# Will this change to a Trainium2 kernel pass its check?

The kernel runs 3 model parts in a row (gptneo, difft, gpt2xl) on the 8 cores of one Trainium2 chip. It is written with Tile and Bass and kept as a source tree under src/, which a build step joins into one file. The check builds it, runs it in the instruction-level simulator with the race detector on, and compares the outputs with a reference. The source before the change passes.

## The change

~~~diff
--- /dev/null
+++ b/src/common/chunks.py
@@ -0,0 +1,24 @@
+PARTS = {2048: ((12, 0), (4, 1536)), 1536: ((12, 0),), 1600: ((16, 0),)}
+def pieces(width, chunks):
+    out, at = [], 0
+    for n, first in PARTS[width]:
+        lo, hi = max(at, chunks.start), min(at + n, chunks.stop)
+        if lo < hi:
+            out.append((lo, hi, at, n, first))
+        at += n
+    return out
+def columns(rows, width, chunks):
+    p = width // sum(n for n, _ in PARTS[width])
+    for lo, hi, at, n, first in pieces(width, chunks):
+        yield lo, hi, rows[:, first : first + n * p].rearrange("t (p c) -> t c p", c=n)[:, lo - at : hi - at, :]
+def chunk(rows, width, c):
+    return next(columns(rows, width, range(c, c + 1)))[2][:, 0, :]
+def matrix(dst, src, width):
+    p = width // sum(n for n, _ in PARTS[width])
+    return [
+        (dst[:, lo:hi, :], src[first : first + n * p, :].rearrange("(p c) n -> p c n", c=n)) for lo, hi, _, n, first in pieces(width, range(0, 99))
+    ]
+def vector(dst, src, width):
+    p = width // sum(n for n, _ in PARTS[width])
+    return [(dst[:, lo:hi], src[first : first + n * p].rearrange("(p c) -> p c", c=n)) for lo, hi, _, n, first in pieces(width, range(0, 99))]
+
--- a/src/common/consts.py
+++ b/src/common/consts.py
@@ -41,31 +41,39 @@
     dve.tensor_copy(out=m.cb[:], in_=m.cst[:]).then_inc(s.cst_v, 1)
     for eng in (k.pe, k.act, k.pool):
         eng.wait_ge(s.cst_v, 2)
-    columns(k, 0, m.vrow0[:], [J["g_a"], J["b_a"]], m.vc1[:, :32])
+    for v in ("g_a", "b_a"):
+        landed(dve, k, J[v])
+    dve.tensor_copy(out=m.vc1[:, :32], in_=m.vb1[:, :32]).then_inc(s.cst_v, 1)
     for eng in (k.act, dve):
         eng.wait_ge(s.cst_v, 3)
 def vectors(k, at, n, i):
-    m = k.m
-    x = lambda *names: [J["x_" + v] for v in names]
-    calls = (
-        None, (m.vrow1, [J[v] for v in ("b_o", "g_m", "b_m", "b_down", "b_up")], m.vc1[:, 32:]), (m.vrow2, [J["d_g_a"], J["d_g_m"]], m.vc2[:]),
-        (m.lamr, [J["lam"]], m.lamc[:]), (m.vrow3, x("g_a", "b_a", "b_o", "g_m", "b_m", "b_down"), m.vc3[:]),
-        (m.vrow4, x("b_q", "b_k", "b_v", "b_up"), m.vc4[:]), (m.vrow5, x("b_last"), m.vc5[:]),
-    )
-    columns(k, i, calls[i][0][:], *calls[i][1:])
+    m, dve = k.m, k.dve
+    if i == 0:
+        x = [J["x_" + v] for v in ("g_a", "b_a", "b_o", "g_m", "b_m", "b_down")]
+        for j in (*(J[f"{v}{h}"] for v in ("b_o", "g_m", "b_m", "b_down") for h in range(2)), J["d_g_a"], J["d_g_m"], *x):
+            landed(dve, k, j)
+        dve.tensor_copy(out=m.vc1[:, 32:96], in_=m.vb1[:, 32:])
+        dve.tensor_copy(out=m.vc2[:], in_=m.vb2[:])
+        dve.tensor_copy(out=m.vc3[:], in_=m.vb3[:])
+        return
+    rows, names, out = (
+        (m.vrow1, ("b_up",), m.vc1[:, 96:]), (m.lamr, ("lam",), m.lamc[:]), (m.vrow4, ("x_b_q", "x_b_k", "x_b_v", "x_b_up"), m.vc4[:]),
+        (m.vrow5, ("x_b_last",), m.vc5[:]),
+    )[i - 1]
+    columns(k, i, rows[:], [J[v] for v in names], out)
 def settle(k, at, n):
     landed(k.dve, k, J["x_core"])
     k.dve.tensor_copy(out=k.m.selown[:], in_=k.m.x_core[:, : k.m.selown.shape[1]]).then_inc(k.s.cst_v, 1)
     for eng in (k.pe, k.act, k.pool, k.dve):
-        eng.wait_ge(k.s.cst_v, 10)
+        eng.wait_ge(k.s.cst_v, 8)
 def columns(k, i, rows, loaded, out):
     n, width = rows.shape
     for j in loaded:
         landed(k.pe, k, j)
-    if i:
+    if i > 1:
         k.pe.wait_ge(k.s.cst_v, 2 + i)
     ps = k.bank[7][:].bitcast(BF16)[:width, :n]
     k.pe.transpose(ps, rows, k.m.identb[:n, :n]).then_inc(k.s.cst_pe, 1)
-    k.dve.wait_ge(k.s.cst_pe, i + 1)
+    k.dve.wait_ge(k.s.cst_pe, i)
     k.dve.tensor_copy(out=out, in_=ps).then_inc(k.s.cst_v, 1)
 
--- a/src/common/own.py
+++ b/src/common/own.py
@@ -1,3 +1,4 @@
+from src.common.chunks import chunk
 from src.common.ctx import ACT, ALU, AX
 PE, DVE, NORM = 2, 10, 3
 TABLE = "natural_log_exp_and_others"
@@ -8,7 +9,8 @@
     if q >= 2:
         k.dve.wait_ge(sent, 16 * (q // 2))
     return h, sent
-def fold(k, e, rx, parts, sel, p, chunks, a, alone=False):
+def fold(k, e, rx, parts, sel, width, chunks, a, alone=False):
+    p = width // chunks
     pe, s = k.pe, k.s
     pe.wait_ge(*rx)
     if e:
@@ -17,7 +19,7 @@
     out = k.bank[7][:p, : chunks * n * a].rearrange("p (c t) -> p c t", c=chunks)
     for t, rows in enumerate(parts):
         for c in range(chunks):
-            last = pe.matmul(out[:, c, t * a : t * a + a], rows[:, c * p : c * p + p], sel, start=True, stop=True)
+            last = pe.matmul(out[:, c, t * a : t * a + a], chunk(rows, width, c), sel, start=True, stop=True)
     last.then_inc(s.ex_pe, PE if alone else 1)
     return out
 def add(k, e, out, psum, res, alone=False):
--- a/src/common/rows.py
+++ b/src/common/rows.py
@@ -1,4 +1,5 @@
 from src.common import exchange
+from src.common.chunks import columns
 from src.common.ctx import ACT, BF16, G
 def evacuate(k, n, out, width, after=()):
     b = n % G
@@ -32,7 +33,10 @@
             eng.wait_ge(*pair)
         eng.wait_ge(s.gfull[b], n // G + 1)
         copy = eng.tensor_copy if n % 2 else eng.copy
-        copy(out=out[:tok, c0 * p : (c0 + here) * p], in_=bank[:tok, : here * p]).then_inc(s.gfree[b], 1)
+        src = bank[:tok, : here * p].rearrange("t (c p) -> t c p", p=p)
+        for lo, hi, dst in columns(out[:tok, :], chunks * p, range(c0, c0 + here)):
+            last = copy(out=dst, in_=src[:, lo - c0 : hi - c0, :])
+        last.then_inc(s.gfree[b], 1)
         n += 1
     return n
 def publish(k, at, n, i, yT, e, dst):
--- a/src/difft/exchange.py
+++ b/src/difft/exchange.py
@@ -29,7 +29,7 @@
     m, s = k.m, k.s
     e, tok = E[f"p{g}"], tokens(g)
     x = m.res[:, :C, tok]
-    ps = own.fold(k, e, (getattr(s, f"a2a_p{g}"), exchange.SENDERS), recv(k, g), m.sel16, 128, C, A)
+    ps = own.fold(k, e, (getattr(s, f"a2a_p{g}"), exchange.SENDERS), recv(k, g), m.sel16, D, C, A)
     own.add(k, e, x, ps, m.y0T[:, :C, tok])
     own.sums(k, e, Q[f"p{g}"], x, 128, C, mean=False)
 def attn_norm(k, at, n, g, load):
@@ -38,6 +38,6 @@
     m, s = k.m, k.s
     e = E[f"e{g}"]
     t0, t1 = GROUPS[g][0] * A, (GROUPS[g][-1] + 1) * A
-    ps = own.fold(k, e, (getattr(s, f"a2a_e{g}"), exchange.SENDERS), recv(k, g), m.sel16, 128, C, A, alone=True)
+    ps = own.fold(k, e, (getattr(s, f"a2a_e{g}"), exchange.SENDERS), recv(k, g), m.sel16, D, C, A, alone=True)
     own.add(k, e, m.y1T[:, :, t0:t1], ps, m.res[:, :C, tokens(g)], alone=True)
 
--- a/src/difft/plan.py
+++ b/src/difft/plan.py
@@ -36,19 +36,20 @@
     return getattr(k.m, f"{name}_{2 - i % 2 if i else 0}")
 def small(k):
     i, m = k.ins, k.m
-    row = lambda name, at: Load("d_" + name, m.vrow2[at : at + C, :], i["difft_" + name].rearrange("(c p) -> c p", p=128))
-    return [row("g_a", 0), row("g_m", C), Load("lam", m.lamr[:], i["difft_lam"][:, :])]
-def matrix(k, name, p=128):
-    return k.ins["difft_w_" + name].rearrange("(c p) n -> p c n", p=p)
+    col = lambda name, at: Load("d_" + name, m.vb2[:, at : at + C], i["difft_" + name].rearrange("(p c) -> p c", c=C))
+    return [col("g_a", 0), col("g_m", C), Load("lam", m.lamr[:], i["difft_lam"][:, :])]
+def matrix(k, name):
+    return k.ins["difft_w_" + name].rearrange("(p c) n -> p c n", c=C)
 def attention_loads(k, gate):
     i, m = k.ins, k.m
+    gate = [*gate, (k.s.ag_h2, 16)]
     turn = lambda name, j, half: Load(f"{name}{half}", m.csr[:, j, :, half, :], i["difft_" + name].rearrange("(t p) f -> p t f", p=128), gate)
     return [
         turn("cos", 0, 0), turn("cos", 0, 1), turn("sin", 1, 0), turn("sin", 1, 1), Load("g_h", m.ghr[:], i["difft_g_h"][:].partition_broadcast(128), gate),
-        *(Load("d_w" + n, getattr(m, "d_w" + n)[:], matrix(k, n), gate) for n in "qkv"), Load("d_wo", m.d_wo[:], matrix(k, "o", E), gate),
+        *(Load("d_w" + n, getattr(m, "d_w" + n)[:], matrix(k, n), gate) for n in "qkv"), Load("d_wo", m.d_wo[:], k.ins["difft_w_o"].rearrange("(c p) n -> p c n", p=E), gate),
     ]
 def gate_loads(k, gate):
     return [Load("d_gate", k.m.d_gate[:], matrix(k, "mgate"), gate), Load("d_up", k.m.d_up[:], matrix(k, "mup"), gate)]
 def down_load(k, gate):
-    return [Load("d_dn", k.m.d_dn[:], matrix(k, "mdown"), [*gate, (k.s.ag_i2, 16)])]
+    return [Load("d_dn", k.m.d_dn[:], k.ins["difft_w_mdown"].rearrange("(c p) n -> p c n", p=128), [*gate, (k.s.ag_i2, 16)])]
 
--- a/src/gpt2xl/enter.py
+++ b/src/gpt2xl/enter.py
@@ -1,4 +1,5 @@
 from src.common import exchange, own, rows
+from src.common.chunks import chunk
 from src.common.ctx import ACT, ALU, G
 from src.gpt2xl.config import A, B, B_A, B_O, C, D, G_A, P
 from src.order import E
@@ -38,12 +39,12 @@
         pe.wait_ge(s.gfree[b], (n + half) // G)
         for j in range(8):
             c = half * 8 + j
-            last = pe.matmul(k.bank[b][:P, j * B : j * B + B], m.x3n[:, c * P : c * P + P], m.selx, start=True, stop=True)
+            last = pe.matmul(k.bank[b][:P, j * B : j * B + B], chunk(m.x3n[:], D, c), m.selx, start=True, stop=True)
         last.then_inc(s.gfull[b], 1)
     b = (n + 2) % G
     pe.wait_ge(s.gfree[b], (n + 2) // G)
     for c in range(C):
-        last = pe.matmul(k.bank[b][:P, c * A : c * A + A], m.x3[:, c * P : c * P + P], m.selown[:], start=True, stop=True)
+        last = pe.matmul(k.bank[b][:P, c * A : c * A + A], chunk(m.x3[:], D, c), m.selown[:], start=True, stop=True)
     last.then_inc(s.gfull[b], 1)
     cols = lambda first, n, w: m.vc3[:, first : first + n].unsqueeze(2).to_broadcast([P, n, w])
     for half in range(2):
--- a/src/gpt2xl/exchange.py
+++ b/src/gpt2xl/exchange.py
@@ -5,7 +5,7 @@
 def attn_out(k, at, n):
     m, s = k.m, k.s
     e, q, x = E["x0"], Q["x0"], m.x_own[:]
-    ps = own.fold(k, e, (s.a2a_x0, exchange.SENDERS), [m.x_recv[:]], m.sel6, P, C, A)
+    ps = own.fold(k, e, (s.a2a_x0, exchange.SENDERS), [m.x_recv[:]], m.sel6, D, C, A)
     own.add(k, e, x, ps, x)
     own.sums(k, e, q, x, P, C, mean=True)
     own.rstd(k, e, q, A, P, D, True, False)
@@ -18,7 +18,7 @@
 def fold_out(k, at, n):
     m, s = k.m, k.s
     e = E["x1"]
-    ps = own.fold(k, e, (s.a2a_x1, exchange.SENDERS), [m.x_recv[:]], m.sel6, P, C, A, alone=True)
+    ps = own.fold(k, e, (s.a2a_x1, exchange.SENDERS), [m.x_recv[:]], m.sel6, D, C, A, alone=True)
     k.dve.wait_ge(s.f_r, 1)
     own.add(k, e, m.y2T[:], ps, m.x_own[:], alone=True)
 
--- a/src/gpt2xl/plan.py
+++ b/src/gpt2xl/plan.py
@@ -37,7 +37,7 @@
     own = lambda v: vec(v)[bass.ds(k.pid * STEP, COLS)].rearrange("(c p) -> c p", p=128)
     return [
         Load("x_core", m.x_core[:], k.nc.inline_tensor(core_table(), name="core_table")[bass.ds(k.pid * 128, 128), :]),
-        *(Load("x_" + v, m.vrow3[j * C : j * C + C, :], vec(v).rearrange("(c p) -> c p", p=P)) for j, v in enumerate(("g_a", "b_a", "b_o", "g_m", "b_m", "b_down"))),
+        *(Load("x_" + v, m.vb3[:, j * C : j * C + C], vec(v).rearrange("(p c) -> p c", c=C)) for j, v in enumerate(("g_a", "b_a", "b_o", "g_m", "b_m", "b_down"))),
         *(Load("x_" + v, m.vrow4[2 * j : 2 * j + 2, :], own(v)) for j, v in enumerate(("b_q", "b_k", "b_v"))),
         Load("x_b_up", m.vrow4[6:VECS4, :], vec("b_up")[: HID - LAST].rearrange("(c p) -> c p", p=128)),
         Load("x_b_last", m.vrow5[:], vec("b_up")[HID - LAST :].rearrange("(c p) -> c p", c=1)),
@@ -48,7 +48,7 @@
 def tall(name, dst, src, gate):
     return [Load(name, dst[:96], src[:96], gate), Load(name + "_4", dst[96:], src[96:], gate)]
 def rows(k, name):
-    return k.ins["gpt2xl_w_" + name].rearrange("(c p) n -> p c n", p=P)
+    return k.ins["gpt2xl_w_" + name].rearrange("(p c) n -> p c n", c=C)
 def qkv_loads(k, gate):
     return [ld for n in "qkv" for ld in tall("x_w" + n, getattr(k.m, "x_w" + n)[:], rows(k, n)[:, :, bass.ds(k.pid * STEP, COLS)], gate)]
 def out_load(k, gate):
--- a/src/gptneo/exchange.py
+++ b/src/gptneo/exchange.py
@@ -16,7 +16,7 @@
     if e == 0:
         k.pe.wait_ge(s.res, 2)
         k.dve.wait_ge(s.res, 2)
-    ps = own.fold(k, e, (getattr(s, f"a2a_o{g}"), exchange.SENDERS), [m.recv[:, t, :] for t in GROUPS[g]], m.sel16, 128, C, A)
+    ps = own.fold(k, e, (getattr(s, f"a2a_o{g}"), exchange.SENDERS), [m.recv[:, t, :] for t in GROUPS[g]], m.sel16, D, C, A)
     own.add(k, e, x, ps, x)
     own.sums(k, e, q, x, 128, C, mean=True)
 def attn_norm(k, at, n, g, load):
--- a/src/gptneo/norm_in.py
+++ b/src/gptneo/norm_in.py
@@ -1,6 +1,6 @@
 from src.common.ctx import ACT, ALU, BF16, G
 from src.common.stream import landed
-from src.gptneo.config import B_A, G_A
+from src.gptneo.config import B_A, C, G_A
 from src.loads import J
 def stats(k, at, n, t):
     m, s, act, dve = k.m, k.s, k.act, k.dve
@@ -36,7 +36,7 @@
     bank = k.bank[b][:].bitcast(BF16)
     for j in range(8):
         c = half * 8 + j
-        last = pe.transpose(bank[:, j * 128 : j * 128 + 128], m.xn[:, c * 128 : c * 128 + 128], m.identb[:])
+        last = pe.transpose(bank[:, j * 128 : j * 128 + 128], m.xn[:].rearrange("t (p c) -> t c p", c=C)[:, c, :], m.identb[:])
     last.then_inc(s.gfull[b], 1)
     eng = k.dve if half else k.act
     eng.wait_ge(s.gfull[b], n // G + 1)
--- a/src/gptneo/out.py
+++ b/src/gptneo/out.py
@@ -1,12 +1,12 @@
 from src.common import exchange, own
-from src.gptneo.config import A, C, GROUPS
+from src.gptneo.config import A, C, D, GROUPS
 from src.gptneo.exchange import tokens
 from src.order import E
 def fold(k, g):
     m, s = k.m, k.s
     e = E[f"d{g}"]
     tok = tokens(g)
-    ps = own.fold(k, e, (getattr(s, f"a2a_d{g}"), exchange.SENDERS), [m.recv[:, t, :] for t in GROUPS[g]], m.sel16, 128, C, A)
+    ps = own.fold(k, e, (getattr(s, f"a2a_d{g}"), exchange.SENDERS), [m.recv[:, t, :] for t in GROUPS[g]], m.sel16, D, C, A)
     k.dve.wait_ge(s.res, 3 + g)
     own.add(k, e, m.y0T[:, :, tok], ps, m.res[:, :, tok])
 
--- a/src/gptneo/own_in.py
+++ b/src/gptneo/own_in.py
@@ -1,6 +1,7 @@
+from src.common.chunks import chunk
 from src.common.ctx import ALU, BF16
 from src.common.stream import landed
-from src.gptneo.config import A, B_O, C, T
+from src.gptneo.config import A, B_O, D, T
 from src.loads import J
 def load(k, at, n, half):
     m, s, pe, dve = k.m, k.s, k.pe, k.dve
@@ -12,7 +13,7 @@
     ps = k.bank[7][:].bitcast(BF16)[:, : 8 * T * A].rearrange("p (c t) -> p c t", c=8)
     for j in range(8):
         c = half * 8 + j
-        last = pe.transpose(ps[:, j, :], m.xrow[: T * A, c * 128 : c * 128 + 128], m.identb[: T * A, : T * A])
+        last = pe.transpose(ps[:, j, :], chunk(m.xrow[: T * A, :], D, c), m.identb[: T * A, : T * A])
     last.then_inc(s.res_pe, 1)
     dve.wait_ge(s.res_pe, half + 1)
     bias = m.vc1[:, B_O + half * 8 : B_O + half * 8 + 8].unsqueeze(2).to_broadcast([128, 8, T * A])
--- a/src/gptneo/plan.py
+++ b/src/gptneo/plan.py
@@ -1,9 +1,9 @@
 from concourse import bass
-from src.common import arena
+from src.common import arena, chunks
 from src.common.ctx import BF16, F32
 from src.common.stream import Load
-from src.gptneo.config import A, C, D, E, H, M, T, VECS
-VECTORS = ("g_a", "b_a", "b_o", "g_m", "b_m", "b_down", "b_up")
+from src.gptneo.config import A, C, D, E, H, M, T
+VECTORS = ("b_o", "g_m", "b_m", "b_down")
 def front(k, at):
     return arena.row(
         k, at,
@@ -20,20 +20,25 @@
     return arena.row(k, up, ("up", [128, C, M * 128], BF16)), arena.row(k, down, ("dn", [128, M, D], BF16))
 def loads(k, consts):
     i, m = k.ins, k.m
-    w = lambda name: i["gptneo_" + name].rearrange("(c p) n -> p c n", p=128)
-    x = i["gptneo_x"]
+    name = lambda v: i["gptneo_" + v]
+    x = name("x")
     xt = lambda t, gate=(): Load(f"x{t}", (m.xin0, m.xin1)[t % 2][:], x[t * 128 : t * 128 + 128, :], gate)
     read = lambda t: [(k.s.ln_v, 3 * t + 3)]
-    at = lambda j: m.vrow0[j * C : j * C + C, :] if j < 2 else m.vrow1[(j - 2) * C : min(j * C + C, VECS) - 2 * C, :]
-    vec = {v: Load(v, at(j), i["gptneo_" + v].rearrange("(c p) -> c p", p=128)) for j, v in enumerate(VECTORS)}
-    up = [Load(f"up{h}", m.up[:, 8 * h : 8 * h + 8, :], w("w_up")[:, 8 * h : 8 * h + 8, :]) for h in range(2)]
+    qkv = {v: Load(v, getattr(m, v)[:], name("w_" + v[1]).rearrange("(p c) n -> p c n", c=C)) for v in ("wq", "wk", "wv")}
     first = [
-        xt(0), *consts, vec["g_a"], vec["b_a"], Load("wq", m.wq[:], w("w_q")), xt(1), Load("wk", m.wk[:], w("w_k")), Load("wv", m.wv[:], w("w_v"))
+        xt(0), *consts, *(Load(v, m.vb1[:, j * C : j * C + C], name(v).rearrange("(p c) -> p c", c=C)) for j, v in enumerate(("g_a", "b_a"))),
+        qkv["wq"], xt(1), qkv["wk"], qkv["wv"],
     ]
+    vectors = [
+        Load(f"{v}{h}", dst, src) for j, v in enumerate(VECTORS, 2) for h, (dst, src) in enumerate(chunks.vector(m.vb1[:, j * C : j * C + C], name(v), D))
+    ]
+    up = [Load(f"up{h}", dst, src) for h, (dst, src) in enumerate(chunks.matrix(m.up[:], name("w_up"), D))]
+    down = name("w_down").rearrange("(c p) n -> p c n", p=128)
     rest = lambda small: [
         *(Load(f"own{t}", m.xrow[t * A : t * A + A, :], x[bass.ds(k.pid * A + t * 128, A), :]) for t in range(T)),
-        *(vec[v] for v in VECTORS[2:]), xt(2, read(0)), Load("wo", m.wo[:], w("w_o")), *small, xt(3, read(1)), *up, xt(4, read(2)),
-        *(Load(f"dn{h}", m.dn[:, 4 * h : 4 * h + 4, :], w("w_down")[:, 4 * h : 4 * h + 4, :], [(k.s.a2a_o0, 16)]) for h in range(2)),
+        xt(2, read(0)), Load("wo", m.wo[:], name("w_o").rearrange("(c p) n -> p c n", p=128)), *vectors,
+        Load("b_up", m.vrow1[:], name("b_up").rearrange("(c p) -> c p", p=128)), *small, xt(3, read(1)), *up, xt(4, read(2)),
+        *(Load(f"dn{h}", m.dn[:, 4 * h : 4 * h + 4, :], down[:, 4 * h : 4 * h + 4, :], [(k.s.a2a_o0, 16)]) for h in range(2)),
     ]
     return first, rest
 
--- a/src/layout.py
+++ b/src/layout.py
@@ -24,11 +24,10 @@
         ("res", [128, neo.C, neo.T * neo.A], F32), ("y0T", [128, neo.C, neo.T * neo.A], BF16),
     )
     recv = arena.row(k, part, ("part0", [128, 2, 2048], BF16), ("part1", [128, 2, 2048], BF16))
-    arena.row(k, part, ("cst", [128, consts.COLS], F32), ("vrow0", [32, 128], BF16))
+    arena.row(k, part, ("cst", [128, consts.COLS], F32))
     arena.row(
         k, recv + 16384,
-        ("vrow1", [neo.VECS - 32, 128], BF16), ("vrow2", [dif.VECS, 128], BF16), ("lamr", [4, dif.E], BF16),
-        ("vrow3", [xl.VECS, xl.P], BF16), ("vrow4", [xl.VECS4, 128], BF16), ("vrow5", [1, xl.LAST], BF16),
+        ("vb1", [128, neo.B_UP], BF16), ("vrow1", [neo.M, 128], BF16), ("vb2", [128, dif.VECS], BF16), ("lamr", [4, dif.E], BF16), ("vb3", [xl.P, xl.VECS], BF16), ("vrow4", [xl.VECS4, 128], BF16), ("vrow5", [1, xl.LAST], BF16),
     )
     gather = arena.row(k, recv, ("recv", [128, 5, 2048], BF16))
     arena.row(k, recv + 1024, ("d_recv", [128, 5, dif.D], BF16))
--- a/src/loads.py
+++ b/src/loads.py
@@ -1,6 +1,6 @@
 ORDER = (
-    "x0", "cst", "g_a", "b_a", "wq", "x1", "wk", "wv", "own0", "own1", "own2", "own3", "own4", "b_o", "g_m", "b_m", "b_down", "b_up",
-    "x2", "wo",
+    "x0", "cst", "g_a", "b_a", "wq", "x1", "wk", "wv", "own0", "own1", "own2", "own3", "own4", "x2", "wo",
+    "b_o0", "b_o1", "g_m0", "g_m1", "b_m0", "b_m1", "b_down0", "b_down1", "b_up",
     "d_g_a", "d_g_m", "lam", "x_core", "x_g_a", "x_b_a", "x_b_o", "x_g_m", "x_b_m", "x_b_down", "x_b_q", "x_b_k", "x_b_v", "x_b_up", "x_b_last",
     "x3", "up0", "up1", "x4", "dn0", "dn1",
     "cos0", "cos1", "sin0", "sin1", "g_h", "d_wq", "d_wk", "d_wv", "d_wo", "x_wq", "x_wq_4", "x_wk", "x_wk_4", "x_wv", "x_wv_4",
--- a/src/schedule.py
+++ b/src/schedule.py
@@ -52,8 +52,8 @@
             (attn.weights, t - 1), (qkv.values, t), (attn.mix, t - 1), (norm_in.turn, t + 1, 1), (oproj.tile, t - 1),
         ]
         if t == 2:
-            for i in range(1, 7):
-                steps.insert(2 * i, (consts.vectors, i))
+            for i in range(5):
+                steps.insert(2 * i + 2, (consts.vectors, i))
             steps.append((consts.settle,))
         if t == 3:
             steps.insert(3, (own_in.load, 0))
@@ -70,9 +70,9 @@
 def feed(k, at, n):
     up, down = (lambda g, j: (ffn.up, g, j)), (lambda g, u: (ffn.down, g, u))
     n = go(
-        k, at, n, (attn.scores, 4), (dprep.cut,), up(0, 0), (attn.weights, 4), up(0, 1), (exchange.attn_fold, 1), (attn.mix, 4), up(0, 2),
-        (exchange.attn_norm, 1, True), (oproj.tile, 4), (load, dplan.attention_loads, ("o", 4)), (load, xplan.qkv_loads, ("o", 4)), up(0, 3),
-        up(1, 0), up(1, 1), (exchange.attn_fold, 2), up(1, 2), (exchange.attn_norm, 2, True), up(1, 3), *(up(2, j) for j in range(4)),
+        k, at, n, (attn.scores, 4), (dprep.cut,), up(0, 0), (attn.weights, 4), (attn.mix, 4), (exchange.attn_fold, 1), (oproj.tile, 4),
+        (load, lambda k, end: dplan.attention_loads(k, end) + xplan.qkv_loads(k, end), ("o", 4)), (exchange.attn_norm, 1, True), up(0, 1), up(0, 2),
+        (exchange.attn_fold, 2), up(0, 3), (exchange.attn_norm, 2, True), *(up(1, j) for j in range(4)), *(up(2, j) for j in range(4)),
         (load, dplan.gate_loads, ("up", 2)),
     )
     return go(
@@ -91,11 +91,11 @@
         (dqkv.turn, 2, q), (dattn.weights, 2), (dqkv.values, 2), (dattn.out, 1), (doproj.tile, 1), (dattn.turn, 2), (dqkv.turn, 2, kk),
         (dattn.mix, 2), (dattn.scores, 3), (rows.publish, 0, k.m.y0T[:], E["d2"], k.y0s[:, :, :]), (dattn.weights, 3), (dattn.out, 2), (doproj.tile, 2),
         (dattn.turn, 3), up(0, 0), (own.fetch,), (dattn.mix, 3), up(0, 1), (dattn.out, 3), (doproj.tile, 3), (load, xplan.key_load, ("do", 3)),
-        up(0, 2), up(0, 3), *(down(0, u) for u in range(3)),
+        (dex.attn_fold, 1), up(0, 2), (dex.attn_norm, 1, True), up(0, 3), *(down(0, u) for u in range(3)),
     )
     n = go(
-        k, at, n, (dex.attn_fold, 1), (dex.attn_norm, 1, True), (dex.attn_fold, 2), (dex.attn_norm, 2, False), (dex.fold_out, 0), (xenter.send,),
-        up(1, 0), up(1, 1), (xenter.norm, True), up(1, 2), (xenter.pick,), up(1, 3), (xqkv.project,), (load, xplan.value_load, ("xq",)),
+        k, at, n, (dex.attn_fold, 2), (dex.attn_norm, 2, True), up(1, 0), (dex.fold_out, 0), (xenter.send,), up(1, 1), up(1, 2), (xenter.norm, True),
+        up(1, 3), (xenter.pick,), (xqkv.project,), (load, xplan.value_load, ("xq",)),
     )
     keys = lambda first: [(xkeys.turn, u) for u in range(first, first + 4)]
     return go(
~~~

## Review

The change permutes the feature chunks, moves vector loads, reorders feed and adds a gate on ag_h2. The question is in which order the engines receive the steps around the reordered feed and the vectors, as src/schedule.py sets it.

~~~text
$ cat -n src/schedule.py | sed -n '1,80p'
1	from src import layout, sections
2	from src.common import consts, own, rows, stream
3	from src.common.ctx import G
4	from src.difft import attn as dattn
5	from src.difft import exchange as dex
6	from src.difft import ffn as dffn
7	from src.difft import oproj as doproj
8	from src.difft import plan as dplan
9	from src.difft import prep as dprep
10	from src.difft import qkv as dqkv
11	from src.gpt2xl import attn as xattn
12	from src.gpt2xl import blocks as xblocks
13	from src.gpt2xl import enter as xenter
14	from src.gpt2xl import exchange as xex
15	from src.gpt2xl import keys as xkeys
16	from src.gpt2xl import plan as xplan
17	from src.gpt2xl import qkv as xqkv
18	from src.gptneo import attn, exchange, ffn, norm_in, oproj, own_in, plan, qkv
19	from src.gptneo import config as neo
20	from src.loads import J
21	from src.order import E
22	def run(k):
23	    layout.take(k)
24	    with sections.section(k):
25	        at = {}
26	        n = front(k, at)
27	        n = feed(k, at, n)
28	        n = difft(k, at, n)
29	        gpt2xl(k, at, n)
30	        sections.finish(k)
31	    sections.store(k)
32	def go(k, at, n, *steps):
33	    for step, *args in steps:
34	        after = step(k, at, n, *args)
35	        n = n if after is None else after
36	    return n
37	def load(k, at, n, make, *slots):
38	    stream.issue(k, J, make(k, *([(k.s.gfull[at[j] % G], at[j] // G + 1)] for j in slots)))
39	def front(k, at):
40	    first, rest = plan.loads(k, consts.loads(k))
41	    stream.issue(k, J, first)
42	    k.pid = k.sp.partition_id()
43	    stream.issue(k, J, rest(dplan.small(k) + xplan.small(k)))
44	    k.act.preload_act_table_set(own.TABLE)
45	    consts.fill(k)
46	    n = go(k, at, 0, (norm_in.stats, 0))
47	    consts.build(k)
48	    n = go(k, at, n, (norm_in.scale, 0), (norm_in.turn, 0, 0), (norm_in.turn, 0, 1))
49	    for t in range(neo.T):
50	        steps = [
51	            (norm_in.stats, t + 1), (qkv.queries, t), (attn.scores, t - 1), (norm_in.scale, t + 1), (qkv.keys, t), (norm_in.turn, t + 1, 0),
52	            (attn.weights, t - 1), (qkv.values, t), (attn.mix, t - 1), (norm_in.turn, t + 1, 1), (oproj.tile, t - 1),
53	        ]
54	        if t == 2:
55	            for i in range(1, 7):
56	                steps.insert(2 * i, (consts.vectors, i))
57	            steps.append((consts.settle,))
58	        if t == 3:
59	            steps.insert(3, (own_in.load, 0))
60	            steps.insert(8, (own_in.load, 1))
61	        steps = [s for s in steps if len(s) == 1 or s[0] is consts.vectors or 0 <= s[1] < neo.T]
62	        if t == 3:
63	            steps.insert(10, (exchange.attn_fold, 0))
64	        if t == 4:
65	            steps = [
66	                (qkv.queries, 4), (exchange.attn_norm, 0, False), (qkv.keys, 4), (attn.scores, 3), (qkv.values, 4), (attn.weights, 3), (attn.mix, 3), (oproj.tile, 3)
67	            ]
68	        n = go(k, at, n, *steps)
69	    return n
70	def feed(k, at, n):
71	    up, down = (lambda g, j: (ffn.up, g, j)), (lambda g, u: (ffn.down, g, u))
72	    n = go(
73	        k, at, n, (attn.scores, 4), (dprep.cut,), up(0, 0), (attn.weights, 4), up(0, 1), (exchange.attn_fold, 1), (attn.mix, 4), up(0, 2),
74	        (exchange.attn_norm, 1, True), (oproj.tile, 4), (load, dplan.attention_loads, ("o", 4)), (load, xplan.qkv_loads, ("o", 4)), up(0, 3),
75	        up(1, 0), up(1, 1), (exchange.attn_fold, 2), up(1, 2), (exchange.attn_norm, 2, True), up(1, 3), *(up(2, j) for j in range(4)),
76	        (load, dplan.gate_loads, ("up", 2)),
77	    )
78	    return go(
79	        k, at, n, down(0, 0), down(0, 1), (dprep.tables,), *(down(0, u) for u in range(2, 8)), *(down(1, u) for u in range(4)), (dex.enter_fold, 0),
80	        down(1, 4), down(1, 5), (dex.enter_norm, 0, True), down(1, 6), down(1, 7), *(down(2, u) for u in range(4)), (load, dplan.down_load, ("dn", 2)),
~~~

src/schedule.py lines 70 to 77 put weights 4 after up(0, 0) in feed. Hazards so far: matched lengths of vectors steps, gate ag_h2 on the load queue, gathers against permuted rows. What do lines 80 to 110 order in the difft and gpt2xl parts?

~~~text
$ cat -n src/schedule.py | sed -n '80,110p'
80	        down(1, 4), down(1, 5), (dex.enter_norm, 0, True), down(1, 6), down(1, 7), *(down(2, u) for u in range(4)), (load, dplan.down_load, ("dn", 2)),
81	    )
82	def difft(k, at, n):
83	    q, kk = 0, 1
84	    up, down = (lambda g, c: (dffn.up, g, c)), (lambda g, u: (dffn.down, g, u))
85	    n = go(
86	        k, at, n, (own.fetch,), (dqkv.heads, 0, q), (dqkv.heads, 0, kk), (dqkv.turn, 0, q), (dqkv.values, 0), (dqkv.turn, 0, kk), (dex.enter_fold, 1),
87	        (dattn.scores, 0), (dex.enter_norm, 1, False), (dattn.weights, 0), (dattn.turn, 0), (dex.enter_fold, 2), (dattn.mix, 0),
88	        (dex.enter_norm, 2, False), (dattn.out, 0), (doproj.tile, 0), (load, xplan.out_load, ("do", 0)),
89	        (dqkv.heads, 1, q), (dqkv.heads, 1, kk), (dqkv.turn, 1, q), (dqkv.values, 1), (dex.attn_fold, 0), (dqkv.turn, 1, kk), (dattn.scores, 1),
90	        (dex.attn_norm, 0, False), (dqkv.heads, 2, q), (dattn.weights, 1), (dattn.turn, 1), (dattn.scores, 2), (dqkv.heads, 2, kk), (dattn.mix, 1),
91	        (dqkv.turn, 2, q), (dattn.weights, 2), (dqkv.values, 2), (dattn.out, 1), (doproj.tile, 1), (dattn.turn, 2), (dqkv.turn, 2, kk),
92	        (dattn.mix, 2), (dattn.scores, 3), (rows.publish, 0, k.m.y0T[:], E["d2"], k.y0s[:, :, :]), (dattn.weights, 3), (dattn.out, 2), (doproj.tile, 2),
93	        (dattn.turn, 3), up(0, 0), (own.fetch,), (dattn.mix, 3), up(0, 1), (dattn.out, 3), (doproj.tile, 3), (load, xplan.key_load, ("do", 3)),
94	        up(0, 2), up(0, 3), *(down(0, u) for u in range(3)),
95	    )
96	    n = go(
97	        k, at, n, (dex.attn_fold, 1), (dex.attn_norm, 1, True), (dex.attn_fold, 2), (dex.attn_norm, 2, False), (dex.fold_out, 0), (xenter.send,),
98	        up(1, 0), up(1, 1), (xenter.norm, True), up(1, 2), (xenter.pick,), up(1, 3), (xqkv.project,), (load, xplan.value_load, ("xq",)),
99	    )
100	    keys = lambda first: [(xkeys.turn, u) for u in range(first, first + 4)]
101	    return go(
102	        k, at, n, *keys(0), down(1, 0), down(1, 1), *keys(4), down(1, 2), down(1, 3), *keys(8), down(1, 4), (xattn.scores,), (load, xplan.up_load),
103	        down(1, 5), (xattn.softmax,), up(2, 0), up(2, 1), (own.fetch,), (xattn.mix,), (load, xplan.down_loads), up(2, 2), (xblocks.oproj,), up(2, 3),
104	        (rows.arrived, 0), (dex.fold_out, 1), down(2, 0), (xex.attn_out,), down(2, 1), down(2, 2),
105	    )
106	def gpt2xl(k, at, n):
107	    go(
108	        k, at, n, (xblocks.up,), (dex.fold_out, 2), (rows.publish, 1, k.m.y1T[:], E["e2"], k.y1s[:, :, :]), (xblocks.down,), (rows.arrived, 1),
109	        (xex.fold_out,), (rows.publish, 2, k.m.y2T[:], E["x1"], k.y2s[:, :, :]), (rows.arrived, 2),
110	    )
~~~

Line 97 of src/schedule.py shows attn_norm 2 of difft with False; the diff makes it True and moves dex.attn_fold 1 ahead. What do own.fold, add, sums, rstd, fetch and the counts PE and DVE in src/common/own.py fix about engine order and semaphores?

~~~text
$ cat -n src/common/own.py | sed -n '1,80p'
1	from src.common.ctx import ACT, ALU, AX
2	PE, DVE, NORM = 2, 10, 3
3	TABLE = "natural_log_exp_and_others"
4	def fetch(k, at, n):
5	    k.act.preload_act_table_set(TABLE)
6	def buffer(k, q):
7	    h, sent = ((k.m.hown0, k.s.txh0), (k.m.hown1, k.s.txh1))[q % 2]
8	    if q >= 2:
9	        k.dve.wait_ge(sent, 16 * (q // 2))
10	    return h, sent
11	def fold(k, e, rx, parts, sel, p, chunks, a, alone=False):
12	    pe, s = k.pe, k.s
13	    pe.wait_ge(*rx)
14	    if e:
15	        pe.wait_ge(s.ex_v, DVE * e - 3)
16	    n = len(parts)
17	    out = k.bank[7][:p, : chunks * n * a].rearrange("p (c t) -> p c t", c=chunks)
18	    for t, rows in enumerate(parts):
19	        for c in range(chunks):
20	            last = pe.matmul(out[:, c, t * a : t * a + a], rows[:, c * p : c * p + p], sel, start=True, stop=True)
21	    last.then_inc(s.ex_pe, PE if alone else 1)
22	    return out
23	def add(k, e, out, psum, res, alone=False):
24	    k.dve.wait_ge(k.s.ex_pe, PE * e + 1)
25	    k.dve.tensor_tensor(out=out, in0=res, in1=psum, op=ALU.add).then_inc(k.s.ex_v, DVE if alone else 1)
26	def sums(k, e, q, x, p, chunks, mean):
27	    s, act, dve, m = k.s, k.act, k.dve, k.m
28	    n = x.shape[2]
29	    sq = m.ex_sq[:p, : chunks * n].rearrange("p (c t) -> p c t", c=chunks)
30	    act.wait_ge(s.ex_v, DVE * e + 1)
31	    act.activation(out=sq, in_=x, func=ACT.Square).then_inc(s.ex_a, 1)
32	    dve.wait_ge(s.ex_v, DVE * e + 1)
33	    if mean:
34	        dve.tensor_reduce(out=m.ex_st[:p, :n], in_=x.rearrange("p c t -> p t c"), axis=AX.X, op=ALU.add)
35	    dve.wait_ge(s.ex_a, NORM * q + 1)
36	    dve.tensor_reduce(out=m.ex_st[:p, n : 2 * n], in_=sq.rearrange("p c t -> p t c"), axis=AX.X, op=ALU.add).then_inc(s.ex_v, 1)
37	def rstd(k, e, q, n, p, width, mean, load):
38	    s, act, dve, pe, m = k.s, k.act, k.dve, k.pe, k.m
39	    pe.wait_ge(s.ex_v, DVE * e + 2)
40	    lo = 0 if mean else n
41	    pe.matmul(k.bank[7][:p, lo : 2 * n], m.ones[:p, :p], m.ex_st[:p, lo : 2 * n], start=True, stop=True).then_inc(s.ex_pe, 1)
42	    if load:
43	        act.preload_act_table_set(TABLE)
44	    if mean:
45	        dve.wait_ge(s.ex_pe, PE * e + 2)
46	        dve.tensor_scalar(out=m.ex_mm[:p, : 2 * n], in0=k.bank[7][:p, : 2 * n], scalar1=1.0 / width, scalar2=None, op0=ALU.mult).then_inc(s.ex_v, 1)
47	        dve.wait_ge(s.ex_v, DVE * e + 3)
48	        dve.tensor_tensor(out=m.ex_var[:p, :n], in0=m.ex_mm[:p, :n], in1=m.ex_mm[:p, :n], op=ALU.mult).then_inc(s.ex_v, 1)
49	        dve.wait_ge(s.ex_v, DVE * e + 4)
50	        dve.tensor_tensor(out=m.ex_var[:p, :n], in0=m.ex_mm[:p, n : 2 * n], in1=m.ex_var[:p, :n], op=ALU.subtract).then_inc(s.ex_v, 1)
51	        act.wait_ge(s.ex_v, DVE * e + 5)
52	        src, scale = m.ex_var[:p, :n], 1.0
53	    else:
54	        act.wait_ge(s.ex_pe, PE * e + 2)
55	        src, scale = k.bank[7][:p, n : 2 * n], 1.0 / width
56	    act.activation(out=m.ex_ln[:p, :n], in_=src, func=ACT.Ln, scale=scale, bias=m.eps[:p, 0:1]).then_inc(s.ex_a, 1)
57	    act.wait_ge(s.ex_a, NORM * q + 2)
58	    act.activation(out=m.ex_rs[:p, :n], in_=m.ex_ln[:p, :n], func=ACT.Exp, scale=-0.5).then_inc(s.ex_a, 1)
59	def apply(k, e, q, h, x, p, chunks, gain, bias=None, mean=False):
60	    s, dve, m = k.s, k.dve, k.m
61	    n = x.shape[2]
62	    shape = [p, chunks, n]
63	    over_c = lambda ap: ap.unsqueeze(1).to_broadcast(shape)
64	    over_t = lambda ap: ap.unsqueeze(2).to_broadcast(shape)
65	    ta = m.ex_ta[:p, : chunks * n].rearrange("p (c t) -> p c t", c=chunks)
66	    tb = m.ex_sq[:p, : chunks * n].rearrange("p (c t) -> p c t", c=chunks)
67	    if mean:
68	        dve.tensor_tensor(out=ta, in0=x, in1=over_c(m.ex_mm[:p, :n]), op=ALU.subtract).then_inc(s.ex_v, 1)
69	        dve.wait_ge(s.ex_v, DVE * e + 6)
70	        dve.wait_ge(s.ex_a, NORM * q + 3)
71	        dve.tensor_tensor(out=tb, in0=ta, in1=over_c(m.ex_rs[:p, :n]), op=ALU.mult).then_inc(s.ex_v, 1)
72	        dve.wait_ge(s.ex_v, DVE * e + 7)
73	        dve.tensor_tensor(out=ta, in0=tb, in1=over_t(gain), op=ALU.mult).then_inc(s.ex_v, 1)
74	        dve.wait_ge(s.ex_v, DVE * e + 8)
75	        dve.tensor_tensor(out=h, in0=ta, in1=over_t(bias), op=ALU.add).then_inc(s.ex_v, 2)
76	    else:
77	        dve.wait_ge(s.ex_a, NORM * q + 3)
78	        dve.tensor_tensor(out=ta, in0=x, in1=over_c(m.ex_rs[:p, :n]), op=ALU.mult).then_inc(s.ex_v, 5)
79	        dve.wait_ge(s.ex_v, DVE * e + 7)
80	        dve.tensor_tensor(out=h, in0=ta, in1=over_t(gain), op=ALU.mult).then_inc(s.ex_v, 3)
~~~

The steps in src/common/own.py wait for and raise ex_pe, ex_v and ex_a. The further question is what the vectors, columns and settle steps of src/common/consts.py wait for and increment before the change.

~~~text
$ cat -n src/common/consts.py | sed -n '1,70p'
1	import numpy as np
2	from concourse import mybir
3	from src.common.ctx import ALU, BF16, EPS
4	from src.common.stream import Load, landed
5	from src.loads import J
6	NEG = -1e30
7	IDENT, MASK_D, MASK_F, SEL16, ROT, SELX, SEL6, SUM, HSEL, COLS = 0, 128, 256, 384, 400, 496, 544, 552, 808, 810
8	def table():
9	    t = np.zeros((128, COLS), np.float32)
10	    i, j = np.arange(128)[:, None], np.arange(128)[None, :]
11	    t[:, IDENT : IDENT + 128] = i == j
12	    t[:, MASK_D : MASK_D + 128] = np.where(j > i, NEG, 0)
13	    t[:, MASK_F : MASK_F + 128] = np.where(j <= i, NEG, 0)
14	    t[:, SEL16 : SEL16 + 16] = i % 16 == np.arange(16)[None, :]
15	    for f in range(48):
16	        t[48 + f, ROT + f], t[f, ROT + 48 + f] = -1, 1
17	        t[2 * f + 1, SELX + f] = 1
18	    t[:, SEL6 : SEL6 + 6] = i % 6 == np.arange(6)[None, :]
19	    for half in range(2):
20	        t[:, SUM + 128 * half : SUM + 128 * half + 128] = (i % 64 == j % 64) & (j // 64 == half)
21	        t[:, HSEL + half] = np.arange(128) // 64 == half
22	    return t
23	def loads(k):
24	    return [Load("cst", k.m.cst[:], k.nc.inline_tensor(table(), name="cst_table")[:, :])]
25	def views(k):
26	    m = k.m
27	    m.identb, m.maskd, m.maskf = (m.cb[:, c : c + 128] for c in (IDENT, MASK_D, MASK_F))
28	    m.sel16 = m.cb[:, SEL16 : SEL16 + 16]
29	    m.rot = m.cb[:96, ROT : ROT + 96]
30	    m.selx, m.sel6 = m.cb[:, SELX : SELX + 48], m.cb[:48, SEL6 : SEL6 + 6]
31	    m.sumsel = [m.cb[:, SUM + 128 * half : SUM + 128 * half + 128] for half in range(2)]
32	def fill(k):
33	    k.dve.memset(k.m.ones[:], 1.0)
34	    k.dve.memset(k.m.eps[:], EPS).then_inc(k.s.cst_v, 1)
35	    k.act.wait_ge(k.s.cst_v, 1)
36	def build(k):
37	    m, s, dve = k.m, k.s, k.dve
38	    landed(dve, k, J["cst"])
39	    dve.tensor_copy(out=m.ident[:], in_=m.cst[:, IDENT : IDENT + 128])
40	    dve.tensor_copy(out=m.hsel[:], in_=m.cst[:, HSEL : HSEL + 2])
41	    dve.tensor_copy(out=m.cb[:], in_=m.cst[:]).then_inc(s.cst_v, 1)
42	    for eng in (k.pe, k.act, k.pool):
43	        eng.wait_ge(s.cst_v, 2)
44	    columns(k, 0, m.vrow0[:], [J["g_a"], J["b_a"]], m.vc1[:, :32])
45	    for eng in (k.act, dve):
46	        eng.wait_ge(s.cst_v, 3)
47	def vectors(k, at, n, i):
48	    m = k.m
49	    x = lambda *names: [J["x_" + v] for v in names]
50	    calls = (
51	        None, (m.vrow1, [J[v] for v in ("b_o", "g_m", "b_m", "b_down", "b_up")], m.vc1[:, 32:]), (m.vrow2, [J["d_g_a"], J["d_g_m"]], m.vc2[:]),
52	        (m.lamr, [J["lam"]], m.lamc[:]), (m.vrow3, x("g_a", "b_a", "b_o", "g_m", "b_m", "b_down"), m.vc3[:]),
53	        (m.vrow4, x("b_q", "b_k", "b_v", "b_up"), m.vc4[:]), (m.vrow5, x("b_last"), m.vc5[:]),
54	    )
55	    columns(k, i, calls[i][0][:], *calls[i][1:])
56	def settle(k, at, n):
57	    landed(k.dve, k, J["x_core"])
58	    k.dve.tensor_copy(out=k.m.selown[:], in_=k.m.x_core[:, : k.m.selown.shape[1]]).then_inc(k.s.cst_v, 1)
59	    for eng in (k.pe, k.act, k.pool, k.dve):
60	        eng.wait_ge(k.s.cst_v, 10)
61	def columns(k, i, rows, loaded, out):
62	    n, width = rows.shape
63	    for j in loaded:
64	        landed(k.pe, k, j)
65	    if i:
66	        k.pe.wait_ge(k.s.cst_v, 2 + i)
67	    ps = k.bank[7][:].bitcast(BF16)[:width, :n]
68	    k.pe.transpose(ps, rows, k.m.identb[:n, :n]).then_inc(k.s.cst_pe, 1)
69	    k.dve.wait_ge(k.s.cst_pe, i + 1)
70	    k.dve.tensor_copy(out=out, in_=ps).then_inc(k.s.cst_v, 1)
~~~

src/common/consts.py showed cst_v counts: 1 in fill, 2 and 3 in build, one per columns step, one in settle, so the changed total is 1+1+1+4+1 = 8. Hazards named: bytes of vb1, vb2, vb3 at recv + 16384; the ag_h2 gate on the load queue; bank 7 before columns 1. What does src/layout.py place at recv + 16384?

~~~text
$ cat -n src/layout.py | sed -n '1,51p'
1	from src.common import arena, consts, sems
2	from src.common.ctx import BF16, F32
3	from src.difft import config as dif
4	from src.difft import plan as dplan
5	from src.gpt2xl import config as xl
6	from src.gpt2xl import plan as xplan
7	from src.gptneo import config as neo
8	from src.gptneo import plan as nplan
9	def take(k):
10	    sems.take(k)
11	    place(k)
12	    arena.banks(k)
13	    consts.views(k)
14	def place(k):
15	    k.base = (k.nc.sbuf_usable_end - k.nc.sbuf_bytes_remaining + 31) // 32 * 32
16	    part = arena.row(
17	        k, 0,
18	        ("cb", [128, consts.COLS], BF16), ("ident", [128, 128], F32), ("hsel", [128, 2], F32), ("ones", [128, 128], F32), ("eps", [128, 1], F32),
19	        ("vc1", [128, neo.VECS], F32), ("vc2", [128, dif.VECS], F32), ("vc3", [xl.P, xl.VECS], F32), ("vc4", [128, xl.VECS4], F32), ("vc5", [xl.LAST, 1], F32),
20	        ("lamc", [dif.E, 4], F32), ("lamp", [dif.E, 2], F32), ("lame", [128, 2], F32), ("cutv", [128, 2], F32),
21	        ("x_core", [128, 8], F32), ("selown", [128, xl.A], BF16), ("x3", [128, xl.D], BF16),
22	        ("ex_sq", [128, 512], F32), ("ex_ta", [128, 512], F32), ("ex_st", [128, 64], F32), ("ex_mm", [128, 64], F32),
23	        ("ex_var", [128, 32], F32), ("ex_ln", [128, 32], F32), ("ex_rs", [128, 32], F32), ("hown0", [128, 512], BF16), ("hown1", [128, 512], BF16),
24	        ("res", [128, neo.C, neo.T * neo.A], F32), ("y0T", [128, neo.C, neo.T * neo.A], BF16),
25	    )
26	    recv = arena.row(k, part, ("part0", [128, 2, 2048], BF16), ("part1", [128, 2, 2048], BF16))
27	    arena.row(k, part, ("cst", [128, consts.COLS], F32), ("vrow0", [32, 128], BF16))
28	    arena.row(
29	        k, recv + 16384,
30	        ("vrow1", [neo.VECS - 32, 128], BF16), ("vrow2", [dif.VECS, 128], BF16), ("lamr", [4, dif.E], BF16),
31	        ("vrow3", [xl.VECS, xl.P], BF16), ("vrow4", [xl.VECS4, 128], BF16), ("vrow5", [1, xl.LAST], BF16),
32	    )
33	    gather = arena.row(k, recv, ("recv", [128, 5, 2048], BF16))
34	    arena.row(k, recv + 1024, ("d_recv", [128, 5, dif.D], BF16))
35	    arena.row(k, recv + 16384, ("x_recv", [xl.B, xl.D], BF16))
36	    front = arena.row(
37	        k, gather, ("hT0", [128, 8, 16, 32], BF16), ("hT1", [128, 8, 16, 32], BF16), ("hT2", [128, 8, 16, 16], BF16), ("hid0", [128, 8, 2, 128], BF16)
38	    )
39	    arena.row(k, gather + 12288, ("xrow", [80, 2048], BF16))
40	    arena.row(k, gather + 4096, ("d_h0", [128, 8, 12, 16], BF16))
41	    arena.row(k, gather + 8192, ("d_h1", [128, 8, 12, 32], BF16))
42	    arena.row(k, gather + 16384, ("d_h2", [128, 8, 12, 16], BF16))
43	    arena.row(k, front - 4096, ("d_hid", [128, 4, 2, 128], BF16))
44	    up = nplan.front(k, front)
45	    qkv = dplan.attention(k, front)
46	    out = qkv + 24576
47	    down, end = nplan.ffn(k, up, up + 32768, out)
48	    dplan.extra(k, out + 6144)
49	    ends = [dplan.gates(k, up) - down, dplan.work(k, down) - end, xplan.matrices(k, front, qkv, out) - up, xplan.work(k, down + 12800) - end]
50	    print("layout", end, k.nc.sbuf_usable_end - k.base - end, ends)
51	    assert max(ends) <= 0
~~~

src/layout.py puts vrow1 to vrow5 and lamr from recv + 16384 on, inside slot 4 of recv. The question is which engine or queue issues the all-gather that increments ag_h2, as src/gptneo/exchange.py sets it, and what it waits for.

~~~text
$ cat -n src/gptneo/exchange.py | sed -n '1,35p'
1	from src.common import exchange, own, rows
2	from src.common.ctx import ALU
3	from src.gptneo.config import A, B_DOWN, B_M, C, D, G_M, GROUPS
4	from src.order import E, Q
5	def tokens(g):
6	    return slice(GROUPS[g][0] * A, (GROUPS[g][-1] + 1) * A)
7	def send(k, g, x, n, rx):
8	    rows.complete(k.pool, k, n)
9	    src, read = exchange.buffer(k, x)
10	    t0, nt = GROUPS[g][0], len(GROUPS[g])
11	    exchange.scatter_rows(k, src[:, :nt, :], k.m.recv[:, t0 : t0 + nt, :], rx, read, A)
12	def attn_fold(k, at, n, g):
13	    m, s = k.m, k.s
14	    e, q = E[f"o{g}"], Q[f"o{g}"]
15	    x = m.res[:, :, tokens(g)]
16	    if e == 0:
17	        k.pe.wait_ge(s.res, 2)
18	        k.dve.wait_ge(s.res, 2)
19	    ps = own.fold(k, e, (getattr(s, f"a2a_o{g}"), exchange.SENDERS), [m.recv[:, t, :] for t in GROUPS[g]], m.sel16, 128, C, A)
20	    own.add(k, e, x, ps, x)
21	    own.sums(k, e, q, x, 128, C, mean=True)
22	def attn_norm(k, at, n, g, load):
23	    m, s = k.m, k.s
24	    e, q = E[f"o{g}"], Q[f"o{g}"]
25	    x = m.res[:, :, tokens(g)]
26	    w = x.shape[2]
27	    own.rstd(k, e, q, w, 128, D, True, load)
28	    h, sent = own.buffer(k, q)
29	    own.apply(k, e, q, h[:, : C * w].rearrange("p (c t) -> p c t", c=C), x, 128, C, m.vc1[:, G_M : G_M + C], m.vc1[:, B_M : B_M + C], mean=True)
30	    bias = m.vc1[:, B_DOWN : B_DOWN + C].unsqueeze(2).to_broadcast([128, C, w])
31	    k.dve.tensor_tensor(out=x, in0=x, in1=bias, op=ALU.add).then_inc(s.res, 1)
32	    k.pool.wait_ge(s.ex_v, own.DVE * (e + 1))
33	    exchange.gather(k, h[:, : C * w], hT(k, g).rearrange("p r c t -> p r (c t)"), getattr(s, f"ag_h{g}"), sent)
34	def hT(k, g):
35	    return (k.m.hT0, k.m.hT1, k.m.hT2)[g][:]
~~~

Line 33 of src/gptneo/exchange.py gathers from pool into ag_h2. The question here is which lines of src/ place DMA work on the sp, pool, act or other queues, and how stream.issue and landed count their semaphores.

~~~text
$ grep -rnE 'k\.sp\b|k\.pool\b|k\.act\.dma|dma_start|collective|def (issue|landed|gather|scatter|send|publish)|eng\.wait|class Load|slot' src
src/gptneo/norm_in.py:42:    eng.wait_ge(s.gfull[b], n // G + 1)
src/gptneo/norm_in.py:45:        eng.wait_ge(s.gfull[v2 % G], v2 // G + 1)
src/gptneo/exchange.py:7:def send(k, g, x, n, rx):
src/gptneo/exchange.py:8:    rows.complete(k.pool, k, n)
src/gptneo/exchange.py:32:    k.pool.wait_ge(s.ex_v, own.DVE * (e + 1))
src/sections.py:14:        k.pool.wait_ge(sem, 16 * uses)
src/sections.py:15:    for eng in (k.pe, k.act, k.dve, k.pool):
src/sections.py:18:    o, sp = k.outs, k.sp
src/sections.py:25:            sp.dma_start(out=rows, in_=src[:, t * 16 : t * 16 + 16, :], max_dma_last_dim=2048)
src/sections.py:26:    sp.dma_start(out=o[2].rearrange("(s a) d -> s a d", s=8), in_=k.y2s[:, :, :])
src/schedule.py:37:def load(k, at, n, make, *slots):
src/schedule.py:38:    stream.issue(k, J, make(k, *([(k.s.gfull[at[j] % G], at[j] // G + 1)] for j in slots)))
src/schedule.py:42:    k.pid = k.sp.partition_id()
src/common/stream.py:2:class Load:
src/common/stream.py:5:def issue(k, order, loads):
src/common/stream.py:9:            k.sp.wait_ge(k.s.ld[j % RING], 16 * (j // RING))
src/common/stream.py:11:            k.sp.wait_ge(sem, value)
src/common/stream.py:12:        k.sp.dma_start(out=ld.dst, in_=ld.src).then_inc(k.s.ld[j % RING], 16)
src/common/stream.py:13:def landed(eng, k, j):
src/common/stream.py:14:    eng.wait_ge(k.s.ld[j % RING], 16 * (j // RING + 1))
src/common/rows.py:7:        eng.wait_ge(sem, value)
src/common/rows.py:8:    eng.wait_ge(k.s.gfull[b], n // G + 1)
src/common/rows.py:17:        eng.wait_ge(k.s.gfree[j % G], j // G + 1)
src/common/rows.py:32:            eng.wait_ge(*pair)
src/common/rows.py:33:        eng.wait_ge(s.gfull[b], n // G + 1)
src/common/rows.py:38:def publish(k, at, n, i, yT, e, dst):
src/common/rows.py:41:    complete(k.pool, k, n - 1)
src/common/rows.py:45:    k.pool.wait_ge(getattr(k.s, f"rx_y{i}"), exchange.SENDERS)
src/common/rows.py:46:    k.pool.nop().then_inc(getattr(k.s, f"y{i}"), 1)
src/common/consts.py:42:    for eng in (k.pe, k.act, k.pool):
src/common/consts.py:43:        eng.wait_ge(s.cst_v, 2)
src/common/consts.py:46:        eng.wait_ge(s.cst_v, 3)
src/common/consts.py:59:    for eng in (k.pe, k.act, k.pool, k.dve):
src/common/consts.py:60:        eng.wait_ge(k.s.cst_v, 10)
src/common/exchange.py:6:def scatter_rows(k, src, dst, rx, read, a):
src/common/exchange.py:8:    k.pool.remote_dma_broadcast_einops(dst, src, rx, read, rearrange=f"R (S a) {free} -> S (R a) {free}", sizes={"a": a, "S": 8})
src/common/exchange.py:9:def gather(k, src, dst, rx, read):
src/common/exchange.py:10:    k.pool.remote_dma_broadcast_einops(dst, src, rx, read, repeat="R p f -> S p R f")
src/common/exchange.py:11:def gather_rows(k, src, dst, rx, read):
src/common/exchange.py:12:    k.pool.remote_dma_broadcast_einops(dst, src, rx, read, repeat="R p f -> S R p f")
(53 lines in all)
~~~

stream.issue uses sp, while the gather into ag_h2 comes from pool. What do evacuate, complete, arrived and publish in src/common/rows.py wait for and write?

~~~text
$ cat -n src/common/rows.py | sed -n '1,46p'
1	from src.common import exchange
2	from src.common.ctx import ACT, BF16, G
3	def evacuate(k, n, out, width, after=()):
4	    b = n % G
5	    eng = k.dve if n % 2 else k.act
6	    for sem, value in after:
7	        eng.wait_ge(sem, value)
8	    eng.wait_ge(k.s.gfull[b], n // G + 1)
9	    src = k.bank[b][: out.shape[0], :width]
10	    if n % 2:
11	        ins = eng.tensor_copy(out=out, in_=src)
12	    else:
13	        ins = eng.activation(out=out, in_=src, func=ACT.Copy)
14	    ins.then_inc(k.s.gfree[b], 1)
15	def complete(eng, k, n):
16	    for j in (n - 1, n):
17	        eng.wait_ge(k.s.gfree[j % G], j // G + 1)
18	def turn(k, n, yT, ready, out, after=()):
19	    pe, s = k.pe, k.s
20	    p, chunks, tok = yT.shape
21	    pe.wait_ge(*ready)
22	    for c0 in range(0, chunks, 8):
23	        b = n % G
24	        pe.wait_ge(s.gfree[b], n // G)
25	        bank = k.bank[b][:].bitcast(BF16)
26	        here = min(8, chunks - c0)
27	        for j in range(here):
28	            last = pe.transpose(bank[:tok, j * p : j * p + p], yT[:, c0 + j, :], k.m.identb[:p, :p])
29	        last.then_inc(s.gfull[b], 1)
30	        eng = k.dve if n % 2 else k.act
31	        for pair in after:
32	            eng.wait_ge(*pair)
33	        eng.wait_ge(s.gfull[b], n // G + 1)
34	        copy = eng.tensor_copy if n % 2 else eng.copy
35	        copy(out=out[:tok, c0 * p : (c0 + here) * p], in_=bank[:tok, : here * p]).then_inc(s.gfree[b], 1)
36	        n += 1
37	    return n
38	def publish(k, at, n, i, yT, e, dst):
39	    p, chunks, tok = yT.shape
40	    n = turn(k, n, yT, (k.s.ex_v, 10 * (e + 1)), k.m.yrow[:], [(k.s.txy, exchange.READ * i)] if i else [])
41	    complete(k.pool, k, n - 1)
42	    exchange.gather_rows(k, k.m.yrow[:tok, : chunks * p], dst, getattr(k.s, f"rx_y{i}"), k.s.txy)
43	    return n
44	def arrived(k, at, n, i):
45	    k.pool.wait_ge(getattr(k.s, f"rx_y{i}"), exchange.SENDERS)
46	    k.pool.nop().then_inc(getattr(k.s, f"y{i}"), 1)
~~~

rows.turn evacuates up to 8 chunks per bank, so gptneo's chunks 8 to 15 become two copies with one increment of gfree; hazards now include that. The question here is where src/gptneo/plan.py places the weights, xin tiles and xn.

~~~text
$ cat -n src/gptneo/plan.py | sed -n '1,38p'
1	from concourse import bass
2	from src.common import arena
3	from src.common.ctx import BF16, F32
4	from src.common.stream import Load
5	from src.gptneo.config import A, C, D, E, H, M, T, VECS
6	VECTORS = ("g_a", "b_a", "b_o", "g_m", "b_m", "b_down", "b_up")
7	def front(k, at):
8	    return arena.row(
9	        k, at,
10	        ("xin0", [128, D], BF16), ("xin1", [128, D], BF16), ("xn", [128, D], BF16),
11	        ("h1_0", [128, C, 128], BF16), ("h1_1", [128, C, 128], BF16),
12	        ("q0", [128, H, 128], BF16), ("q1", [128, H, 128], BF16), ("kT", [128, H, T * 128], BF16), ("v", [128, T, H * E], BF16),
13	        ("p", [128, H, 384], BF16), ("pT", [128, H, 3, 128], BF16), ("mix0", [128, H, 128], BF16), ("mix1", [128, H, 128], BF16),
14	        ("bn", [128, 4, 6], F32), ("mv", [128, 2], F32), ("lnv", [128, 1], F32), ("rstd", [128, 1], F32),
15	        ("mx", [128, H], F32), ("nm", [128, H], F32), ("rs", [128, H], F32), ("ri", [128, H], F32),
16	        ("wq", [128, C, H * E], BF16), ("wk", [128, C, H * E], BF16), ("wv", [128, C, H * E], BF16), ("wo", [128, H, D], BF16),
17	    )
18	def ffn(k, up, down, hidden):
19	    arena.row(k, hidden, ("hid1", [128, M, 2, 128], BF16), ("hid2", [128, M, 1, 128], BF16))
20	    return arena.row(k, up, ("up", [128, C, M * 128], BF16)), arena.row(k, down, ("dn", [128, M, D], BF16))
21	def loads(k, consts):
22	    i, m = k.ins, k.m
23	    w = lambda name: i["gptneo_" + name].rearrange("(c p) n -> p c n", p=128)
24	    x = i["gptneo_x"]
25	    xt = lambda t, gate=(): Load(f"x{t}", (m.xin0, m.xin1)[t % 2][:], x[t * 128 : t * 128 + 128, :], gate)
26	    read = lambda t: [(k.s.ln_v, 3 * t + 3)]
27	    at = lambda j: m.vrow0[j * C : j * C + C, :] if j < 2 else m.vrow1[(j - 2) * C : min(j * C + C, VECS) - 2 * C, :]
28	    vec = {v: Load(v, at(j), i["gptneo_" + v].rearrange("(c p) -> c p", p=128)) for j, v in enumerate(VECTORS)}
29	    up = [Load(f"up{h}", m.up[:, 8 * h : 8 * h + 8, :], w("w_up")[:, 8 * h : 8 * h + 8, :]) for h in range(2)]
30	    first = [
31	        xt(0), *consts, vec["g_a"], vec["b_a"], Load("wq", m.wq[:], w("w_q")), xt(1), Load("wk", m.wk[:], w("w_k")), Load("wv", m.wv[:], w("w_v"))
32	    ]
33	    rest = lambda small: [
34	        *(Load(f"own{t}", m.xrow[t * A : t * A + A, :], x[bass.ds(k.pid * A + t * 128, A), :]) for t in range(T)),
35	        *(vec[v] for v in VECTORS[2:]), xt(2, read(0)), Load("wo", m.wo[:], w("w_o")), *small, xt(3, read(1)), *up, xt(4, read(2)),
36	        *(Load(f"dn{h}", m.dn[:, 4 * h : 4 * h + 4, :], w("w_down")[:, 4 * h : 4 * h + 4, :], [(k.s.a2a_o0, 16)]) for h in range(2)),
37	    ]
38	    return first, rest
~~~

The question here is what src/gptneo/ffn.py waits for in up and down, which hid tiles it writes and where it reads hT, with oproj 4 now ahead of up(0, 1).

~~~text
$ cat -n src/gptneo/ffn.py | sed -n '1,59p'
1	from src.common import exchange, rows
2	from src.common.ctx import ACT, G
3	from src.common.stream import landed
4	from src.gptneo.config import A, B_UP, C, GROUPS, M
5	from src.gptneo.exchange import hT, send
6	from src.loads import J
7	from src.order import E
8	UP = M // 2
9	def hidden(k, g):
10	    return (k.m.hid0, k.m.hid1, k.m.hid2)[g]
11	def up(k, at, n, g, j):
12	    m, s, pe, act = k.m, k.s, k.pe, k.act
13	    h = hT(k, g)
14	    nt = len(GROUPS[g])
15	    w = nt * 128
16	    b = n % G
17	    if j == 0:
18	        pe.wait_ge(getattr(s, f"ag_h{g}"), 16)
19	    if g == 0 and j == 0:
20	        landed(pe, k, J["up0"])
21	        landed(pe, k, J["up1"])
22	    pe.wait_ge(s.gfree[b], n // G)
23	    for i in range(2):
24	        col = (2 * j + i) * 128
25	        out = k.bank[b][:, i * w : i * w + w].rearrange("p (r t) -> p r t", r=8)
26	        for c in range(C):
27	            last = pe.matmul(out, m.up[:, c, col : col + 128], h[:, :, c, :], start=c == 0, stop=c == C - 1)
28	    last.then_inc(s.gfull[b], 1)
29	    act.wait_ge(s.gfull[b], n // G + 1)
30	    for i in range(2):
31	        c = 2 * j + i
32	        last = act.activation(
33	            out=hidden(k, g)[:, c, :, :].rearrange("p t (r a) -> p r t a", a=A),
34	            in_=k.bank[b][:, i * w : i * w + w].rearrange("p (r t a) -> p r t a", r=8, t=nt),
35	            func=ACT.Gelu_apprx_tanh, bias=m.vc1[:, B_UP + c : B_UP + c + 1],
36	        )
37	    last.then_inc(s.gfree[b], 1)
38	    at["up", g] = n
39	    return n + 1
40	def down(k, at, n, g, u):
41	    m, s, pe = k.m, k.s, k.pe
42	    i, cb = u // 4, u % 4
43	    nup = at["up", g]
44	    part, after = exchange.buffer(k, E[f"d{g}"])[0], exchange.free(k, E[f"d{g}"])
45	    b = n % G
46	    if i == 0 and cb == 0:
47	        pe.wait_ge(s.gfree[nup % G], nup // G + 1)
48	        if g == 0:
49	            landed(pe, k, J["dn0"])
50	            landed(pe, k, J["dn1"])
51	    pe.wait_ge(s.gfree[b], n // G)
52	    for c in range(M):
53	        last = pe.matmul(k.bank[b][:], hidden(k, g)[:, c, i, :], m.dn[:, c, cb * 512 : cb * 512 + 512], start=c == 0, stop=c == M - 1)
54	    last.then_inc(s.gfull[b], 1)
55	    rows.evacuate(k, n, part[:, i, cb * 512 : cb * 512 + 512], 512, after)
56	    at["dn", g] = n
57	    if u == 4 * len(GROUPS[g]) - 1:
58	        send(k, g, E[f"d{g}"], n, getattr(s, f"a2a_d{g}"))
59	    return n + 1
~~~

The question here is what src/gptneo/oproj.py waits for, which part buffer and scatter it uses, and which slot it records for the load gate.

~~~text
$ cat -n src/gptneo/oproj.py | sed -n '1,27p'
1	from src.common import exchange, rows
2	from src.common.ctx import G
3	from src.common.stream import landed
4	from src.gptneo.config import GROUP_OF, GROUPS, H
5	from src.gptneo.exchange import send
6	from src.loads import J
7	from src.order import E
8	def tile(k, at, n, t):
9	    m, s, pe = k.m, k.s, k.pe
10	    g, nmix = GROUP_OF[t], at["mix", t]
11	    part = exchange.buffer(k, E[f"o{g}"])[0][:, t - GROUPS[g][0], :]
12	    after = exchange.free(k, E[f"o{g}"])
13	    mix = (m.mix0, m.mix1)[t % 2]
14	    pe.wait_ge(s.gfree[nmix % G], nmix // G + 1)
15	    if t == 0:
16	        landed(pe, k, J["wo"])
17	    for cb in range(4):
18	        b = (n + cb) % G
19	        pe.wait_ge(s.gfree[b], (n + cb) // G)
20	        for hh in range(H):
21	            last = pe.matmul(k.bank[b][:], mix[:, hh, :], m.wo[:, hh, cb * 512 : cb * 512 + 512], start=hh == 0, stop=hh == H - 1)
22	        last.then_inc(s.gfull[b], 1)
23	        rows.evacuate(k, n + cb, part[:, cb * 512 : cb * 512 + 512], 512, after)
24	    at["o", t] = n + 3
25	    if t == GROUPS[g][-1]:
26	        send(k, g, E[f"o{g}"], n + 3, getattr(s, f"a2a_o{g}"))
27	    return n + 4
~~~

Line 14 of src/gptneo/oproj.py waits for gfree of the mix slot. The question is how src/difft/ffn.py waits for its gather, banks and hidden tile, since attn_fold 1 now stands before up(0, 2), attn_norm 1 between up(0, 2) and up(0, 3), and up(1, 0) before fold_out 0.

~~~text
$ cat -n src/difft/ffn.py | sed -n '1,58p'
1	from src.common import exchange, rows
2	from src.common.ctx import ACT, ALU, G
3	from src.common.stream import landed
4	from src.difft.config import A, C, GROUPS, M
5	from src.difft.exchange import hT, send
6	from src.loads import J
7	from src.order import E
8	def up(k, at, n, g, c2):
9	    at["gu", g, c2] = n
10	    m, s, pe, act, dve = k.m, k.s, k.pe, k.act, k.dve
11	    h = hT(k, g)
12	    nt = len(GROUPS[g])
13	    w = nt * 128
14	    b, sg = n % G, (m.sg0, m.sg1)[c2 % 2]
15	    if c2 == 0:
16	        pe.wait_ge(getattr(s, f"ag_f{g}"), 16)
17	        if g == 0:
18	            landed(pe, k, J["d_gate"])
19	            landed(pe, k, J["d_up"])
20	    pe.wait_ge(s.gfree[b], n // G)
21	    for i, weights in enumerate((m.d_gate, m.d_up)):
22	        out = k.bank[b][:, i * w : i * w + w].rearrange("p (r t) -> p r t", r=8)
23	        for c in range(C):
24	            last = pe.matmul(out, weights[:, c, c2 * 128 : c2 * 128 + 128], h[:, :, c, :], start=c == 0, stop=c == C - 1)
25	    last.then_inc(s.gfull[b], 1)
26	    act.wait_ge(s.gfull[b], n // G + 1)
27	    if c2 >= 2:
28	        sg_2 = at["gu", g, c2 - 2]
29	        act.wait_ge(s.gfree[sg_2 % G], sg_2 // G + 1)
30	    act.activation(out=sg[:, :w], in_=k.bank[b][:, :w], func=ACT.Silu).then_inc(s.sg_a, 1)
31	    dve.wait_ge(s.sg_a, M * g + c2 + 1)
32	    if c2 == 0:
33	        read = at["gd", g - 1] if g else at["dn", 0]
34	        dve.wait_ge(s.gfull[read % G], read // G + 1)
35	    dve.tensor_tensor(
36	        out=m.d_hid[:, c2, :nt, :].rearrange("p t (r a) -> p r t a", a=A), in0=sg[:, :w].rearrange("p (r t a) -> p r t a", r=8, a=A),
37	        in1=k.bank[b][:, w : 2 * w].rearrange("p (r t a) -> p r t a", r=8, a=A), op=ALU.mult,
38	    ).then_inc(s.gfree[b], 1)
39	    return n + 1
40	def down(k, at, n, g, u):
41	    m, s, pe = k.m, k.s, k.pe
42	    i, cb = u // 3, u % 3
43	    nup = at["gu", g, M - 1]
44	    part, after = exchange.buffer(k, E[f"e{g}"])[0], exchange.free(k, E[f"e{g}"])
45	    b = n % G
46	    if i == 0 and cb == 0:
47	        pe.wait_ge(s.gfree[nup % G], nup // G + 1)
48	        if g == 0:
49	            landed(pe, k, J["d_dn"])
50	    pe.wait_ge(s.gfree[b], n // G)
51	    for c in range(M):
52	        last = pe.matmul(k.bank[b][:], m.d_hid[:, c, i, :], m.d_dn[:, c, cb * 512 : cb * 512 + 512], start=c == 0, stop=c == M - 1)
53	    last.then_inc(s.gfull[b], 1)
54	    rows.evacuate(k, n, part[:, i, cb * 512 : cb * 512 + 512], 512, after)
55	    at["gd", g] = n
56	    if u == 3 * len(GROUPS[g]) - 1:
57	        send(k, g, E[f"e{g}"], n, getattr(s, f"a2a_e{g}"))
58	    return n + 1
~~~

Line 16 of src/difft/ffn.py waits for ag_f, and its line 34 guards d_hid. src/gpt2xl/qkv.py and src/difft/prep.py were not read, and operand-stride rules remain open. Does the changed kernel build, run without a race and match the reference?

## Verdict

1. The change permutes feature chunks, moves vectors to vb tiles, reorders feed and difft, and gates the attention loads on ag_h2.
2. Values: neo entry uses (p c) on both x and q, k, v weights. From own_in on, both residual and w_up use 12 + 4 chunks; the first 12 equal difft's 1536 = 128*12 layout. gpt2xl chunks and rows use 16. rows.turn restores natural order.
3. cst_v: 1 fill + 1 cb + 1 vc1 + 4 columns + 1 settle = 8, the awaited count. Bank 7 columns remain serialised.
4. The vb tiles lie in recv slot 4. Scatter o2 follows up(0, 0), which waits for ag_h0 of every core (ffn.py line 18); that gather follows settle.
5. sp blocks on ag_h2, but pool issues that gather (gptneo/exchange.py line 33). up 0 and 1 use loads queued earlier; the gated attention loads of difft are consumed after attn_norm 2. No cycle.
6. oproj 4 waits for mix's gfree (line 14) and precedes up(1, 0), so hid1 cannot overwrite wo early.
7. E order is unchanged. sg0 reuse in up(1, 0) follows attn_fold 2's ACT wait on DVE; d_hid has line 34.
8. Weightiest risks: two copies with one gfree increment, likely safe through engine order; strided operands, DMA lengths and the unread gpt2xl/qkv.py stay open, likely harmless.

Forecast: passes.

## The check

~~~text
tile_stack_gptneo_difft_gpt2xl.py: 41 modules, 1760 lines
Relative error of output 0 in the simulator: 4.185e-03
Relative error of output 1 in the simulator: 6.020e-03
Relative error of output 2 in the simulator: 7.256e-03
1 passed
~~~

## What the pass rests on

The changed kernel passed with relative errors 4.185e-03, 6.020e-03 and 7.256e-03. Difft takes chunks 0 to 11 of y0T as its 1536 features. With an 8 + 8 split that stays self-consistent inside gptneo, which outputs go wrong?

The 12 + 4 split in PARTS makes chunks 0 to 11 of gptneo's y0T equal features 0 to 1535 in the order p*12 + c, which difft's (p c) weights, gains and d_recv folds use. An 8 + 8 split stays consistent between own_in, w_up, the vectors and rows.turn, so y0 should stay right. But y0T[:, :C] then holds features 0 to 1023 and half of the next 1024 in another order, so difft should norm, gather and add wrong features, and gpt2xl should inherit them.

~~~diff
--- a/src/common/chunks.py
+++ b/src/common/chunks.py
@@ -1,4 +1,4 @@
-PARTS = {2048: ((12, 0), (4, 1536)), 1536: ((12, 0),), 1600: ((16, 0),)}
+PARTS = {2048: ((8, 0), (8, 1024)), 1536: ((12, 0),), 1600: ((16, 0),)}
 def pieces(width, chunks):
     out, at = [], 0
     for n, first in PARTS[width]:
~~~

Likely wrong values: the kernel should build and run without a race, output 0 should stay near a relative error of 4e-03, and outputs 1 and 2 should miss the reference by a wide margin.

~~~text
tile_stack_gptneo_difft_gpt2xl.py: 41 modules, 1760 lines
Relative error of output 0 in the simulator: 4.185e-03
Relative error of output 1 in the simulator: 1.412e+00
Relative error of output 2 in the simulator: 1.373e+00
E   AssertionError: relative error 1.411735e+00 > 2e-2 in output 1
E   assert 1.411735358695501 < 0.02
1 failed
~~~

## Why

In src/common/chunks.py, PARTS splits gptneo's 2048 features into 12 + 4 chunks. Chunks 0 to 11 of y0T therefore hold features 0 to 1535 as p*12 + c, the order in which difft's new (p c) loads fill d_wq, d_gate and vb2. With this split the check passed. With 8 + 8, output 0 kept its error of 4.185e-03, while outputs 1 and 2 rose to 1.412 and 1.373, and the check failed on output 1. The runs do not isolate the settle count of 8 on cst_v, the ag_h2 gate on the sp queue, or the reordered steps in src/schedule.py. In the source before the change and in the version that passed, y0T's first twelve chunks held features 0 to 1535 in the order of d_wq; in the run that failed they did not.

Read before the verdict: src/schedule.py:1-80, src/schedule.py:80-110, src/common/own.py:1-80, src/common/consts.py:1-70, src/layout.py:1-51, src/gptneo/exchange.py:1-35, src/common/rows.py:1-46, src/gptneo/plan.py:1-38, src/gptneo/ffn.py:1-59, src/gptneo/oproj.py:1-27, src/difft/ffn.py:1-58.
